# Will this change to a Trainium2 kernel pass its check?

The kernel runs 3 model parts in a row (w2v, aftf, olmo1) on the 8 cores of one Trainium2 chip. It is written with Tile and Bass and kept as a source tree under src/, which a build step joins into one file. The check builds it, runs it in the instruction-level simulator with the race detector on, and compares the outputs with a reference. The source before the change passes.

## The change

~~~diff
--- a/src/aftf/groups.py
+++ b/src/aftf/groups.py
@@ -1,7 +1,7 @@
 from types import SimpleNamespace
 from src.aftf.config import BA, BM, BUP, EPS, GA, GM, MINE
 ENTER = SimpleNamespace(T=MINE, at=0, z="zg2", h="x1_s", vec="vec2", gain=GA, bias=BA, banks=(4, 5))
-PROJECT = SimpleNamespace(T=MINE, mix="mix2_d", w=("wo2a", "wo2b"), bias_row=None, halves=(0, 2), xb="xC", x="xC", z="zg2", scratch="stg2", row=1, eps=EPS, after="bd2")
+PROJECT = SimpleNamespace(T=MINE, mix="mix2_d", w=("wo2a", "wo2b"), bias_row=None, sums=(0, 1), turned=(2, 3), turn="turnC", xb="xC", x="xC", z="zg2", scratch="stg2", row=1, eps=EPS, after="bd2")
 def stripe(h):
     return SimpleNamespace(
         T=32, at=32 * h, z="zg2", h=f"h2_s{h}", vec="vec2", gain=GM, bias=BM, banks=((4, 5), (0, 2))[h], hd=f"h2_d{h}", wup="wup2", hid=f"hid2_{h}", bup=BUP,
--- a/src/aftf/plan.py
+++ b/src/aftf/plan.py
@@ -20,6 +20,7 @@
     "rden": (114 * KB, (128, 512), F32, 10, 10),
     "mix2_s": (119 * KB, (128, 8, 64), BF16, 10, 12),
     "mix2_d": (120 * KB, (128, 8, 64), BF16, 10, 12),
+    "turnC": (115 * KB, (128, 2, 256), BF16, 12, 12),
     "xC": (110 * KB, (64, 1024), F32, 8, 15),
     "zg2": (205 * KB, (64, 1024), BF16, 8, 15),
     **{f"h2_s{h}": (124 * KB + 512 + 512 * h, (128, 8, 32), BF16, 12, 14) for h in range(2)},
--- a/src/common/project.py
+++ b/src/common/project.py
@@ -1,31 +1,37 @@
 from src.common import norms
 from src.common.section import section
 from src.common.types import ACTF, ALU
-def matmuls(K, p, loads=()):
-    nc, a, T = K.nc, K.A, p.T
-    mix, ws = a[p.mix], [a[n] for n in p.w]
+def run(K, p, loads=()):
+    nc, a, T, ident = K.nc, K.A, p.T, K.A["ident"]
+    mix, ws, turn, x, xb, sc = a[p.mix], [a[n] for n in p.w], a[p.turn], a[p.x], a[p.xb], a[p.scratch][0 : p.T, p.row, :]
     with section(K, "project_" + p.x) as s:
-        for half, bank in enumerate(p.halves):
-            ps, cols = a.bank(bank)[0:T, :], slice(512 * half, 512 * half + 512)
-            if p.bias_row:
-                nc.tensor.matmul(ps, lhsT=a["ones"][0:1, 0:T], rhs=a[p.bias_row][0:1, cols], start=True, stop=False)
-                s.last(s.pe, a["ones"], a[p.bias_row])
-            for r in range(8):
-                mm = nc.tensor.matmul(ps, lhsT=mix[:, r, :], rhs=ws[r * len(ws) // 8][:, r % (8 // len(ws)), cols], start=r == 0 and not p.bias_row, stop=r == 7)
-                if half == r == 0:
-                    K.stream.put(K, s, loads, s.pe.tick(mm))
-            s.free(s.pe.tick(mm), a.pair[bank // 2])
-        s.last(s.pe, mix, *ws)
-def statistics(K, p):
-    nc, a, T = K.nc, K.A, p.T
-    x, xb, sc = a[p.x], a[p.xb], a[p.scratch][0:T, p.row, :]
-    with section(K, "stats_" + p.x) as s:
-        for half, bank in enumerate(p.halves):
-            ps, cols = a.bank(bank), slice(512 * half, 512 * half + 512)
-            s.dve.wait(s.dve.tick(nc.vector.tensor_tensor(out=x[:, cols], in0=xb[:, cols], in1=ps[0:T, :], op=ALU.add)))
-            s.last(s.dve, a.pair[bank // 2])
+        copied = []
+        for half, (clock, copy) in enumerate(((s.dve, nc.vector.tensor_copy), (s.act, nc.scalar.copy))):
+            ps = a.bank(p.sums[half])[:, 0 : 4 * T]
+            for j in range(4):
+                out, cols = ps[:, T * j : T * j + T], slice(512 * half + 128 * j, 512 * half + 128 * j + 128)
+                if p.bias_row:
+                    nc.tensor.matmul(out, lhsT=a[p.bias_row][0:1, cols], rhs=a["ones"][0:1, 0:T], start=True, stop=False)
+                    s.last(s.pe, a["ones"], a[p.bias_row])
+                for r in range(8):
+                    w = ws[r * len(ws) // 8][:, r % (8 // len(ws)), cols]
+                    mm = nc.tensor.matmul(out, lhsT=w, rhs=mix[:, r, :], start=r == 0 and not p.bias_row, stop=r == 7)
+                    if half == j == r == 0:
+                        K.stream.put(K, s, loads, s.pe.tick(mm))
+            clock.wait(s.pe.tick(mm))
+            copied.append(clock.tick(copy(turn[:, half, :], ps)))
+            s.last(clock, turn, a.pair[p.sums[half] // 2])
+        for half in range(2):
+            ps, cols = a.half(p.turned[half])[0:T, 0:512], slice(512 * half, 512 * half + 512)
+            s.pe.wait(copied[half])
+            for j in range(4):
+                mm = nc.tensor.transpose(ps[:, 128 * j : 128 * j + 128], turn[:, half, T * j : T * j + T], ident[:, :])
+            s.dve.wait(s.pe.tick(mm))
+            s.dve.wait(s.dve.tick(nc.vector.tensor_tensor(out=x[:, cols], in0=xb[:, cols], in1=ps, op=ALU.add)))
+            s.last(s.dve, a.pair[p.turned[half] // 2])
             ready = s.dve.tick(nc.vector.bn_stats(out=sc[:, 2 + 6 * half : 8 + 6 * half], in_=x[:, cols]))
         norms.rstd(s, nc, sc, p.eps, a["power"][0:T, 0:1], norms.mean_var(s, nc, sc, ready))
+        s.last(s.pe, mix, turn, ident, *ws)
         s.last(s.dve, x, xb)
         s.last(s.pool, a["power"], a[p.scratch])
 def norm(K, p):
--- a/src/schedule.py
+++ b/src/schedule.py
@@ -39,8 +39,7 @@
         attend.steps(K, both, 12, rest, head=lambda s: w2v_enter.tiles(K, s))
         scatter(K, "mixA_d", "mixA_s")
         attend.steps(K, both, 3, rest, kept=attend.FLIPS, loads={0: olmo1_load.gate_up(K, "up_l0", "up_h0", "up_l1")})
-        project.matmuls(K, A)
-        project.statistics(K, A)
+        project.run(K, A)
         aftf_load.columns(K)
         project.norm(K, A)
         project.columns(K, A)
@@ -65,9 +64,8 @@
         project.columns(K, aftf_groups.ENTER)
         x1 = gather(K, "x1_d", "x1_s", later=True)
         enter.residual(K, a["yA"])
-        project.matmuls(K, B)
+        project.run(K, B)
         near.weigh(K)
-        project.statistics(K, B)
         near.flip(K)
         project.norm(K, B)
         project.columns(K, B)
@@ -79,8 +77,7 @@
         olmo1_fold.run(K, "gate", 0)
         tables.load(K, ACTF.Gelu_apprx_tanh)
         mlp.run(K, B, (0, 1), loads=aftf_load.late(K, 1))
-        project.matmuls(K, P, aftf_load.up(K) + aftf_load.down(K))
-        project.statistics(K, P)
+        project.run(K, P, aftf_load.up(K) + aftf_load.down(K))
         project.norm(K, P)
         mlp.run(K, B, (2,))
         for p in (C, D):
--- a/src/w2v/groups.py
+++ b/src/w2v/groups.py
@@ -4,7 +4,7 @@
 def names(g, banks):
     n = g.name
     return SimpleNamespace(
-        T=g.mine, mix=f"mix{n}_d", w=("wo1",), bias_row="bo1", halves=((0, 2), (6, 7))["AB".index(n)], xb=f"x{n}b", x="x" + n, z="zg", h=f"h{n}_s", scratch="stg1", row="AB".index(n), vec="vec1", gain=GM, bias=BM, eps=EPS,
+        T=g.mine, mix=f"mix{n}_d", w=("wo1",), bias_row="bo1", sums=((0, 1), (6, 7))["AB".index(n)], turned=((2, 3), (0, 1))["AB".index(n)], turn="turn" + n, xb=f"x{n}b", x="x" + n, z="zg", h=f"h{n}_s", scratch="stg1", row="AB".index(n), vec="vec1", gain=GM, bias=BM, eps=EPS,
         after="bd1", banks=banks, hd=f"h{n}_d", wup="wup1", hid="hid" + n, bup=BUP, wdn="wdn1", ps=f"p{n}_s", pd=f"p{n}_d", y="y" + n, at=0,
     )
 GROUP = {"A": names(A, (5, 7)), "B": names(B, (4, 5))}
--- a/src/w2v/plan.py
+++ b/src/w2v/plan.py
@@ -44,6 +44,8 @@
     **{f"pB_d{h}": (143 * KB + 6144 * h, (128, 8, 384), BF16, 11, 13) for h in range(2)},
     "yA": (193 * KB, (64, 1024), BF16, 8, 10),
     "yB": (195 * KB, (96, 1024), BF16, 13, 14),
+    "turnA": (112 * KB, (128, 2, 256), BF16, 4, 7),
+    "turnB": (159 * KB, (128, 2, 384), BF16, 8, 8),
     "rows0": (22 * KB, (1, 2304), BF16, 0, 0),
     "rows1": (27 * KB, (1, 2688), BF16, 0, 1),
     "vec0": (198 * KB + 576, (128, 18), F32, 0, 2),
~~~

## Review

Nothing has been read yet beyond the change itself, which swaps the matmul operands in project.py and adds the tiles turnA, turnB and turnC. Which files make up src/, and where would placement, banks and waits be set?

~~~text
$ wc -l src/*
    1 src/NAME
    3 src/aftf/config.py
   18 src/aftf/enter.py
   10 src/aftf/groups.py
   32 src/aftf/load.py
   60 src/aftf/mix.py
   31 src/aftf/near.py
   39 src/aftf/plan.py
  206 src/build.py
   29 src/common/arena.py
   17 src/common/consts.py
   22 src/common/context.py
   40 src/common/exchange.py
   31 src/common/finish.py
   56 src/common/mlp.py
   19 src/common/norms.py
   64 src/common/project.py
   40 src/common/section.py
   14 src/common/stores.py
   26 src/common/stream.py
    5 src/common/tables.py
    5 src/common/types.py
   13 src/common/vectors.py
   10 src/common/warm.py
    6 src/main.py
    2 src/olmo1/config.py
   50 src/olmo1/down.py
   26 src/olmo1/enter.py
   18 src/olmo1/fold.py
   26 src/olmo1/gateup.py
   21 src/olmo1/load.py
   21 src/olmo1/plan.py
  141 src/schedule.py
    8 src/shards.py
  127 src/w2v/attend.py
   22 src/w2v/config.py
  137 src/w2v/enter.py
   10 src/w2v/groups.py
   38 src/w2v/load.py
   57 src/w2v/plan.py
  115 src/w2v/qkv.py
 1616 total
~~~

The listing gave the files and showed arena.py and section.py under src/common as candidates for placement and waits. How does arena.py place tiles, define banks and split pairs and halves?

~~~text
$ cat -n src/common/arena.py | sed -n '1,29p'
1	from src.common.types import BF16, F32
2	SIZE = 207 * 1024
3	PAIRS = 4
4	ROOT = {"y0_root": [1280, 1024], "y1_root0": [256, 1024], "y1_root1": [256, 1024], "y2_root": [256, 2048]}
5	def width(shape, dtype):
6	    n = 4 if dtype == F32 else 2
7	    for d in shape[1:]:
8	        n *= d
9	    return n
10	def check(plan):
11	    rows = [(o, o + width(s, t), a, b, n) for n, (o, s, t, a, b) in plan.items()]
12	    for i, (lo, hi, a, b, n) in enumerate(rows):
13	        assert hi <= SIZE and lo % 32 == 0, f"{n} ends at {hi}"
14	        for lo2, hi2, a2, b2, n2 in rows[:i]:
15	            assert hi <= lo2 or hi2 <= lo or b < a2 or b2 < a, f"{n} and {n2} share bytes in stages {max(a, a2)}..{min(b, b2)}"
16	class Arena:
17	    def __init__(self, nc, slab, plan):
18	        check(plan)
19	        base = nc.lookup_mloc(slab).addr
20	        self.t = {n: nc.alloc_sbuf_tensor_at(n, list(s), t, offset=base + o) for n, (o, s, t, _, _) in plan.items()}
21	        for name, shape in ROOT.items():
22	            self.t[name] = nc.dram_tensor(name, shape, BF16)
23	        self.pair = [nc.alloc_psum_tensor(f"pair{i}", [128, 2, 512], F32) for i in range(PAIRS)]
24	    def __getitem__(self, name):
25	        return self.t[name]
26	    def bank(self, i):
27	        return self.pair[i // 2][:, i % 2, :]
28	    def half(self, i):
29	        return self.pair[i // 2][:, i % 2, :].bitcast(BF16)
~~~

The listing gave section.py 40 lines. How does a section record waits, ticks, last uses and frees of tiles and bank pairs?

~~~text
$ cat -n src/common/section.py | sed -n '1,40p'
1	from contextlib import contextmanager
2	ENGINES = ("tensor", "scalar", "vector", "gpsimd")
3	def whole(t):
4	    return t[tuple(slice(None) for _ in t.shape)]
5	class Clock:
6	    def __init__(self, section, engine, sem):
7	        self.section, self.engine, self.sem, self.n, self.seen = section, engine, sem, 0, {}
8	    def tick(self, step):
9	        step.then_inc(self.sem, 1)
10	        self.n += 1
11	        return self, self.n
12	    def wait(self, *marks):
13	        for clock, n in marks:
14	            if clock.section is self.section and self.seen.get(clock, 0) < n:
15	                self.seen[clock] = n
16	                self.engine.wait_ge(clock.sem, n)
17	class Section:
18	    def __init__(self, nc, sems, done):
19	        self.done, self.at_end, self.loads = done, {}, {}
20	        self.sp = Clock(self, nc.sync, None)
21	        self.clocks = [Clock(self, getattr(nc, e), sem) for e, sem in zip(ENGINES, sems)]
22	        self.pe, self.act, self.dve, self.pool = self.clocks
23	    def free(self, mark, *tensors):
24	        self.done.setdefault((mark[0].sem, mark[1]), []).extend(map(whole, tensors))
25	    def last(self, clock, *tensors):
26	        for t in tensors:
27	            self.at_end[clock, t.name] = t
28	    def close(self):
29	        for (clock, _), t in self.at_end.items():
30	            self.free((clock, clock.n), t)
31	        for c in self.clocks:
32	            if c.n:
33	                self.done.setdefault((c.sem, c.n), [])
34	@contextmanager
35	def section(K, name):
36	    done = {}
37	    with K.nc.named_scope(name), K.tc.tile_critical(name=name, done=done):
38	        s = Section(K.nc, K.sems, done)
39	        yield s
40	        s.close()
~~~

The change adds turnA and turnB to this plan. Which tiles of the w2v plan lie at the bytes of turnA and turnB, and in which phases?

~~~text
$ cat -n src/w2v/plan.py | sed -n '1,57p'
1	from src.common.types import BF16, F32
2	KB = 1024
3	PLAN = {
4	    **{f"xt{t}": ((46 + 2 * t) * KB, (128, 1024), BF16, 0, 0) for t in range(5)},
5	    "xe1": (56 * KB, (80, 1024), BF16, 0, 0),
6	    "sq": (147 * KB + 512, (128, 4, 1024), BF16, 0, 0),
7	    "h0_s": (58 * KB, (128, 8, 80), BF16, 0, 1),
8	    "h0_0": (0, (128, 8, 640), BF16, 0, 2),
9	    "h0_1": (10 * KB, (128, 8, 640), BF16, 0, 2),
10	    "wq1": (121 * KB, (128, 8, 128), BF16, 0, 2),
11	    "wk1": (123 * KB, (128, 8, 128), BF16, 0, 2),
12	    "wv1": (125 * KB, (128, 8, 128), BF16, 0, 2),
13	    "vT": (190 * KB, (128, 640), BF16, 1, 2),
14	    "qA": (135 * KB, (128, 512), BF16, 0, 6),
15	    "qB": (136 * KB, (128, 768), BF16, 0, 6),
16	    "kT0": (137 * KB + 512, (128, 1280), BF16, 0, 6),
17	    "kT1": (156 * KB + 256, (128, 1280), BF16, 0, 7),
18	    "v": (140 * KB, (128, 10, 128), BF16, 0, 6),
19	    "p0": (142 * KB + 512, (128, 640), BF16, 2, 6),
20	    "p1": (142 * KB + 1792, (128, 640), BF16, 2, 6),
21	    "p2": (142 * KB + 3072, (128, 640), BF16, 2, 6),
22	    "p3": (142 * KB + 4352, (128, 640), BF16, 2, 6),
23	    **{f"pT{i}": ((181 * KB, 147 * KB + 512)[i // 2] + 4480 * (i % 2), (128, 5, 448), BF16, 2, 6) for i in range(4)},
24	    "wo1": (70 * KB, (128, 8, 1024), BF16, 0, 7),
25	    "wup1": (86 * KB, (128, 8, 512), BF16, 0, 9),
26	    "wdn1": (94 * KB, (128, 4, 1024), BF16, 0, 11),
27	    "xA": (102 * KB, (64, 1024), F32, 0, 8),
28	    "xB": (106 * KB, (96, 1024), F32, 0, 13),
29	    "xAb": (110 * KB, (64, 1024), BF16, 0, 5),
30	    "xBb": (195 * KB, (96, 1024), BF16, 0, 9),
31	    "mixA_s": (114 * KB, (128, 8, 64), BF16, 2, 4),
32	    "mixA_d": (115 * KB, (128, 8, 64), BF16, 0, 4),
33	    "mixB_s": (116 * KB, (128, 8, 96), BF16, 3, 7),
34	    "mixB_d": (117 * KB + 512, (128, 8, 96), BF16, 0, 7),
35	    "hA_s": (121 * KB, (128, 8, 64), BF16, 4, 6),
36	    "hB_s": (122 * KB, (128, 8, 96), BF16, 7, 9),
37	    "hA_d": (127 * KB, (128, 8, 512), BF16, 0, 6),
38	    "hB_d": (143 * KB, (128, 8, 768), BF16, 7, 9),
39	    "hidA": (159 * KB, (128, 4, 512), BF16, 6, 6),
40	    "hidB": (159 * KB, (128, 4, 768), BF16, 9, 11),
41	    **{f"pA_s{h}": (165 * KB + 4096 * h, (128, 8, 256), BF16, 6, 7) for h in range(2)},
42	    **{f"pA_d{h}": (173 * KB + 4096 * h, (128, 8, 256), BF16, 0, 8) for h in range(2)},
43	    **{f"pB_s{h}": (181 * KB + 6144 * h, (128, 8, 384), BF16, 12, 13) for h in range(2)},
44	    **{f"pB_d{h}": (143 * KB + 6144 * h, (128, 8, 384), BF16, 11, 13) for h in range(2)},
45	    "yA": (193 * KB, (64, 1024), BF16, 8, 10),
46	    "yB": (195 * KB, (96, 1024), BF16, 13, 14),
47	    "rows0": (22 * KB, (1, 2304), BF16, 0, 0),
48	    "rows1": (27 * KB, (1, 2688), BF16, 0, 1),
49	    "vec0": (198 * KB + 576, (128, 18), F32, 0, 2),
50	    "vec1": (197 * KB, (128, 40), F32, 0, 13),
51	    "bo1": (66 * KB, (1, 1024), BF16, 0, 7),
52	    "bd1": (68 * KB, (96, 1024), BF16, 0, 13),
53	    "st1": (62 * KB + 512, (128, 6, 16), F32, 0, 1),
54	    "stg1": (197 * KB + 768, (128, 2, 16), F32, 4, 13),
55	    "att1": (63 * KB, (128, 22, 4), F32, 2, 6),
56	    "zg": (64 * KB, (96, 1024), BF16, 4, 7),
57	}
~~~

The change adds turnC at 115 KB to this plan. Which tiles of the aftf plan lie near it in phase 12?

~~~text
$ cat -n src/aftf/plan.py | sed -n '1,39p'
1	from src.common.types import BF16, F32
2	KB = 1024
3	PLAN = {
4	    "pos": (42 * KB, (128, 4, 512), BF16, 2, 9),
5	    "nearT": (156 * KB + 256, (128, 1280), BF16, 8, 10),
6	    "wq2": (22 * KB, (128, 8, 128), BF16, 6, 10),
7	    "wk2": (24 * KB, (128, 8, 128), BF16, 6, 10),
8	    "wv2": (20 * KB, (128, 8, 128), BF16, 6, 10),
9	    "wup2": (26 * KB, (128, 8, 512), BF16, 12, 14),
10	    "wdn2": (34 * KB, (128, 4, 1024), BF16, 12, 14),
11	    "wo2a": (165 * KB, (128, 4, 1024), BF16, 8, 12),
12	    "wo2b": (173 * KB, (128, 4, 1024), BF16, 9, 12),
13	    "x1_s": (123 * KB + 512, (128, 8, 64), BF16, 8, 10),
14	    "x1_d": (135 * KB, (128, 8, 512), BF16, 7, 10),
15	    "heT": (62 * KB, (128, 512), BF16, 10, 10),
16	    "hvT": (63 * KB, (128, 512), BF16, 10, 10),
17	    "sig": (64 * KB, (128, 512), BF16, 10, 10),
18	    "heN": (65 * KB, (128, 4, 128), BF16, 10, 10),
19	    "hvN": (66 * KB, (128, 4, 128), BF16, 10, 10),
20	    "rden": (114 * KB, (128, 512), F32, 10, 10),
21	    "mix2_s": (119 * KB, (128, 8, 64), BF16, 10, 12),
22	    "mix2_d": (120 * KB, (128, 8, 64), BF16, 10, 12),
23	    "xC": (110 * KB, (64, 1024), F32, 8, 15),
24	    "zg2": (205 * KB, (64, 1024), BF16, 8, 15),
25	    **{f"h2_s{h}": (124 * KB + 512 + 512 * h, (128, 8, 32), BF16, 12, 14) for h in range(2)},
26	    **{f"h2_d{h}": ((127 + 4 * h) * KB, (128, 8, 256), BF16, 10, 14) for h in range(2)},
27	    **{f"hid2_{h}": ((155 + 2 * h) * KB, (128, 4, 256), BF16, 14, 14) for h in range(2)},
28	    **{f"p2_{h}_s{j}": ((165 + 8 * h + 2 * j) * KB, (128, 8, 128), BF16, 14, 15) for h in range(2) for j in range(2)},
29	    **{f"p2_{h}_d{j}": ((169 + 8 * h + 2 * j) * KB, (128, 8, 128), BF16, 13, 15) for h in range(2) for j in range(2)},
30	    "y2": (42 * KB, (64, 1024), BF16, 15, 17),
31	    "bo2": (199 * KB, (64, 1024), BF16, 2, 8),
32	    "bd2": (201 * KB, (64, 1024), BF16, 2, 15),
33	    "vec2": (197 * KB + 160, (128, 40), F32, 0, 15),
34	    "rows20": (159 * KB, (1, 2432), BF16, 0, 5),
35	    "rows21": (165 * KB, (1, 2560), BF16, 0, 5),
36	    "stg2": (197 * KB + 512, (128, 3, 16), F32, 4, 15),
37	    "negmax": (198 * KB + 512, (128, 8), F32, 0, 10),
38	    "bkrow": (198 * KB + 128, (1, 128), BF16, 0, 10),
39	}
~~~

The change replaces matmuls and statistics by run at three places of the schedule. In which phases do these calls stand, and what stands around them?

~~~text
$ cat -n src/schedule.py | sed -n '1,80p'
1	from src.aftf import enter, mix, near
2	from src.aftf import groups as aftf_groups
3	from src.aftf import load as aftf_load
4	from src.aftf import plan as aftf_plan
5	from src.common import arena, consts, exchange, finish, mlp, project, stores, tables, warm
6	from src.common.context import Kernel
7	from src.common.types import ACTF
8	from src.olmo1 import down, gateup
9	from src.olmo1 import enter as olmo1_enter
10	from src.olmo1 import fold as olmo1_fold
11	from src.olmo1 import load as olmo1_load
12	from src.olmo1 import plan as olmo1_plan
13	from src.w2v import attend, load, qkv
14	from src.w2v import enter as w2v_enter
15	from src.w2v import config as w2v
16	from src.w2v import plan as w2v_plan
17	from src.w2v.groups import GROUP
18	PLAN = {**consts.PLAN, **w2v_plan.PLAN, **aftf_plan.PLAN, **olmo1_plan.PLAN}
19	def run(tc, ins, outs):
20	    nc = tc.nc
21	    with nc.sbuf_tensor("arena", [128, arena.SIZE // 4], arena.F32) as slab:
22	        K = Kernel(tc, ins, outs, arena.Arena(nc, slab, PLAN))
23	        with tc.manual_schedule():
24	            stages(K)
25	def stages(K):
26	    a, load_ = K.A, K.stream.issue
27	    A, B, (C, D), P = GROUP["A"], GROUP["B"], aftf_groups.STRIPES, aftf_groups.PROJECT
28	    load_(K, "first", load.first(K))
29	    load.entered(K)
30	    consts.make(K)
31	    qkv.zeros(K)
32	    load_(K, "late_rows", load.late_rows(K) + aftf_load.rows(K))
33	    K.read_rank()
34	    with exchange.round_of(K, 5, "h0_1", "mixA_d", "hA_d", "pA_d0", "pA_d1"):
35	        w2v_enter.rows_first(K)
36	        gather(K, "h0_1", "h0_s")
37	        both = attend.Attend(K, (w2v.A, w2v.B))
38	        rest = qkv.Rest(K, load.project(K) + load.kept(K) + load.up(K) + load.down(K) + load.after(K) + aftf_load.positions(K) + aftf_load.after(K) + olmo1_load.vectors(K))
39	        attend.steps(K, both, 12, rest, head=lambda s: w2v_enter.tiles(K, s))
40	        scatter(K, "mixA_d", "mixA_s")
41	        attend.steps(K, both, 3, rest, kept=attend.FLIPS, loads={0: olmo1_load.gate_up(K, "up_l0", "up_h0", "up_l1")})
42	        project.matmuls(K, A)
43	        project.statistics(K, A)
44	        aftf_load.columns(K)
45	        project.norm(K, A)
46	        project.columns(K, A)
47	        gather(K, "hA_d", "hA_s")
48	        attend.steps(K, both, 5, rest)
49	        tables.load(K, ACTF.Gelu_apprx_tanh)
50	        olmo1_load.cast(K)
51	        mlp.run(K, A, range(4), range(4), dve=False, loads=olmo1_load.gate_up(K, "up_h1") + aftf_load.early(K) + olmo1_load.gate_up(K, "gate_l0"))
52	        olmo1_fold.run(K, "up", 0)
53	        olmo1_fold.run(K, "up", 1)
54	        scatter(K, "pA_d0", "pA_s0")
55	        project.bias(K, A)
56	        mlp.run(K, A, downs=range(4, 8), dve=False)
57	        pA = scatter(K, "pA_d1", "pA_s1", later=True)
58	        attend.steps(K, both, 6, rest, loads={4: aftf_load.late(K, 0)})
59	        pA()
60	    with exchange.round_of(K, 6, "mixB_d", "x1_d", "hB_d", "mix2_d", "h2_d0", "h2_d1"):
61	        scatter(K, "mixB_d", "mixB_s")
62	        finish.run(K, A, ("stg2", 0))
63	        warm.run(K, 9)
64	        enter.run(K, a["yA"])
65	        project.columns(K, aftf_groups.ENTER)
66	        x1 = gather(K, "x1_d", "x1_s", later=True)
67	        enter.residual(K, a["yA"])
68	        project.matmuls(K, B)
69	        near.weigh(K)
70	        project.statistics(K, B)
71	        near.flip(K)
72	        project.norm(K, B)
73	        project.columns(K, B)
74	        x1()
75	        gather(K, "hB_d", "hB_s")
76	        project.bias(K, B)
77	        mix.run(K, olmo1_load.gate_up(K, "gate_h0"))
78	        scatter(K, "mix2_d", "mix2_s")
79	        olmo1_fold.run(K, "gate", 0)
80	        tables.load(K, ACTF.Gelu_apprx_tanh)
~~~

The plans place turnA at 112 to 113 KB beside xAb (ends 112 KB), turnB at 159 KB and turnC at 115 KB. Open hazards: olmo1 tiles at those bytes; banks 1 and 3 (A, P) and 0 and 1 (B), formerly untouched. Which banks does attend use and keep across project A?

~~~text
$ cat -n src/w2v/attend.py | sed -n '1,75p'
1	from src.common.section import section
2	from src.common.types import ACTF, ALU, AX
3	from src.w2v.config import BLOCK
4	from src.w2v.load import BV
5	def units(g, b):
6	    q0, n = g.spans[b]
7	    return [(g, b, e, q0 + 128 * i, 128 * i) for i in range(n // 128) for e in range(2)] + [(g, b, None, q0 + n - 64, n - 64)]
8	def pieces(g, b):
9	    q, end = g.spans[b][0], sum(g.spans[b])
10	    while q < end:
11	        stop = min(end, (q // 256 + 1) * 256)
12	        yield q - g.spans[b][0], q // 256, q % 256 // 32, (stop - q) // 32
13	        q = stop
14	FLIPS = (4, 6)
15	BREAK = 2
16	class Attend:
17	    def __init__(self, K, groups):
18	        self.K, self.s, self.i = K, None, 0
19	        first, second = ([u for b in range(2) for u in units(g, b)] for g in groups)
20	        self.todo = first + [None] * BREAK + second
21	        self.exps, self.scaled, self.flipped, self.copied, self.mixed = [], [], [], [], []
22	    def into(self, s):
23	        self.s = s
24	    def ends(self, i):
25	        if not 0 <= i < len(self.todo) or not self.todo[i]:
26	            return False
27	        after = self.todo[i + 1] if i + 1 < len(self.todo) else None
28	        return not after or after[:2] != self.todo[i][:2]
29	    def at(self, i):
30	        return self.todo[i] if 0 <= i < len(self.todo) else None
31	    def step(self, rest=None):
32	        K, s, i, n = self.K, self.s, self.i, len(self.todo)
33	        if self.at(i - 4):
34	            self.copied.append(copy(K, s, self.todo[i - 4], i - 4, *self.flipped[i - 4]))
35	        elif 0 <= i - 4 < n:
36	            self.copied.append(self.copied[-1])
37	        if rest:
38	            rest.go(s, i, 0)
39	        if self.at(i):
40	            self.exps.append(weigh(K, s, self.todo[i], i, self.exps[-2:-1], [m for m, _ in self.flipped[i - 4 : i - 3]]))
41	        elif i < n:
42	            self.exps.append(self.exps[-1])
43	        if rest:
44	            rest.go(s, i, 1)
45	        if self.at(i - 3):
46	            self.flipped.append(flip(K, s, i - 3, FLIPS[(i - 3) % 2], self.scaled[i - 3], self.copied[-2:-1]))
47	        elif 0 <= i - 3 < n:
48	            self.flipped.append((self.flipped[-1][0], FLIPS[(i - 3) % 2]))
49	        if rest:
50	            rest.go(s, i, 2)
51	        if self.at(i - 1):
52	            self.scaled.append(scale(K, s, i - 1, self.exps[i - 1]))
53	        elif 0 <= i - 1 < n:
54	            self.scaled.append(self.scaled[-1])
55	        for j, late in ((i - 5, True), (i - 4, False)):
56	            if self.ends(j) and (self.todo[j][0].name == "B" and self.todo[j][1] == 0) == late:
57	                self.mixed.append(mix(K, s, *self.todo[j][:2], self.copied[-2:], self.mixed[-1:]))
58	        self.i += 1
59	def weigh(K, s, unit, i, pair_free, p_free):
60	    nc, a = K.nc, K.A
61	    g, b, e, q0, _ = unit
62	    q, pair, p, att = a["q" + g.name], a.pair[i % 2], a[f"p{i % 4}"], a["att1"]
63	    st = att[:, i, :]
64	    s.pe.wait(*pair_free)
65	    for half in range(2):
66	        c = BLOCK * b + 320 * half
67	        for e1 in (0, 1) if e is None else (e,):
68	            rows, kT = slice(64 * e1, 64 * e1 + 64), a[f"kT{e1}"]
69	            out, cols = (pair[rows, half, 0:320], slice(q0, q0 + 64)) if e is None else (pair[:, half, 0:320], slice(q0, q0 + 128))
70	            step = nc.tensor.matmul(out, lhsT=q[:, cols], rhs=kT[:, c : c + 320], start=True, stop=True)
71	    s.dve.wait(s.pe.tick(step))
72	    top = s.dve.tick(nc.vector.tensor_reduce(out=st[:, 0:1], in_=pair[:, :, 0:320], axis=AX.XY, op=ALU.max, negate=True))
73	    s.act.wait(top, *p_free)
74	    out = p[:, :].rearrange("p (h c) -> p h c", h=2)
75	    s.last(s.pe, q, a["kT0"], a["kT1"])
~~~

The first part of attend.py ends at line 75. What do its remaining lines do with banks, kept flips and waits?

~~~text
$ cat -n src/w2v/attend.py | sed -n '76,127p'
76	    s.last(s.act, pair, att, p)
77	    return s.act.tick(nc.scalar.activation(out=out, in_=pair[:, :, 0:320], func=ACTF.Exp, bias=st[:, 0:1], scale=1.0, accum_out=st[:, 1:2]))
78	def scale(K, s, i, ready):
79	    nc, p, att = K.nc, K.A[f"p{i % 4}"], K.A["att1"]
80	    st = att[:, i, :]
81	    s.dve.wait(ready)
82	    s.dve.wait(s.dve.tick(nc.vector.reciprocal(st[:, 2:3], st[:, 1:2])))
83	    s.last(s.dve, p, att)
84	    return s.dve.tick(nc.vector.tensor_scalar(out=p[:, :], in0=p[:, :], scalar1=st[:, 2:3], scalar2=None, op0=ALU.mult))
85	def flip(K, s, i, bank, ready, bank_free):
86	    nc, p, ps = K.nc, K.A[f"p{i % 4}"], K.A.half(bank)
87	    s.pe.wait(ready, *bank_free)
88	    for r in range(5):
89	        step = nc.tensor.transpose(ps[:, 128 * r : 128 * r + 128], p[:, 128 * r : 128 * r + 128], K.A["ident"][:, :])
90	    s.last(s.pe, p, K.A["ident"], K.A.pair[bank // 2])
91	    return s.pe.tick(step), bank
92	def copy(K, s, unit, i, ready, bank):
93	    nc, a = K.nc, K.A
94	    _, b, e, _, c = unit
95	    cols = a.half(bank)[:, 0:640].rearrange("p (r t) -> p r t", r=5)
96	    clock, put = (s.dve, nc.vector.tensor_copy) if i % 4 == 3 else (s.act, nc.scalar.copy)
97	    clock.wait(ready)
98	    for e1 in (0, 1) if e is None else (e,):
99	        pT, n = a[f"pT{2 * b + e1}"], 64 if e is None else 128
100	        step = put(pT[:, :, c : c + n], cols[:, :, 64 * e1 : 64 * e1 + 64] if e is None else cols)
101	        s.last(clock, pT, a.pair[bank // 2])
102	    return clock.tick(step)
103	def mix(K, s, g, b, ready, bank_free):
104	    nc, a, n = K.nc, K.A, g.spans[b][1]
105	    out, mixed = a.bank(5)[:, 0:n], a[f"mix{g.name}_s"]
106	    s.pe.wait(*ready, *bank_free)
107	    for r in range(5):
108	        for e in range(2):
109	            rows, pT = slice(64 * e, 64 * e + 64), a[f"pT{2 * b + e}"]
110	            step = nc.tensor.matmul(out[rows, :], lhsT=a["v"][:, 5 * b + r, rows], rhs=pT[:, r, 0:n], start=r == 0, stop=r == 4)
111	            s.last(s.pe, pT, a["v"])
112	    s.dve.wait(s.pe.tick(step))
113	    for c, h, s0, ns in pieces(g, b):
114	        dst, src = mixed[:, s0 : s0 + ns, 32 * h : 32 * h + 32], out[:, c : c + 32 * ns].rearrange("p (s i) -> p s i", i=32)
115	        step = nc.vector.tensor_scalar(out=dst, in0=src, scalar1=a["vec1"][:, BV : BV + 1], scalar2=None, op0=ALU.add)
116	    s.last(s.dve, mixed, a["vec1"], a.pair[2])
117	    return s.dve.tick(step)
118	def steps(K, attend, n, rest=None, kept=FLIPS[:1], head=None, loads={}):
119	    with section(K, f"attend{attend.i}") as s:
120	        if head:
121	            head(s)
122	        attend.into(s)
123	        for i in range(n):
124	            attend.step(rest)
125	            if i in loads:
126	                K.stream.put(K, s, loads[i], (s.pe, s.pe.n))
127	    assert len(attend.copied) == len(attend.flipped) or attend.flipped[-1][1] in kept, "the transposes of a paused unit would be lost"
~~~

Attend keeps transposes only in banks 4 and 6 (FLIPS) over the pause and project A uses 0 to 3, so that is closed. The w2v and aftf plans show no other tile at the bytes of the three turn tiles in their stages. Does the olmo1 plan place a tile there?

~~~text
$ cat -n src/olmo1/plan.py | sed -n '1,21p'
1	from src.common.types import BF16, F32
2	KB = 1024
3	AT = {"gate_l0": (0, 3, 16), "gate_l1": (8, 4, 16), "up_l0": (46, 3, 16), "up_l1": (54, 3, 16), "up_h0": (26, 3, 6), "up_h1": (34, 6, 6), "gate_h0": (181, 10, 11), "gate_h1": (70, 13, 15)}
4	DOWN = {"dn00": (70, 16), "dn01": (78, 13), "dn10": (165, 16), "dn11": (26, 16)}
5	PLAN = {
6	    **{n: (o * KB, (128, 4, 1024), BF16, since, until) for n, (o, since, until) in AT.items()},
7	    **{n: (o * KB, (128, 2, 2048), BF16, since, 17) for n, (o, since) in DOWN.items()},
8	    **{f"ft{i}": ((16 + 2 * i) * KB, (128, 1024), BF16, 6, 15) for i in range(2)},
9	    "z3_s": (67 * KB, (128, 8, 32), BF16, 15, 16),
10	    "z3_d": (135 * KB, (128, 8, 256), BF16, 11, 16),
11	    **{f"hid3_s{q}": ((62 + q) * KB, (128, 2, 256), BF16, 16, 17) for q in range(4)},
12	    "sg0": (193 * KB, (128, 256), F32, 16, 16),
13	    "sg1": (194 * KB, (128, 256), F32, 16, 16),
14	    "y1T": (66 * KB, (128, 256), BF16, 15, 17),
15	    **{f"p3_s{h}": ((102 + o) * KB, (128, 8, n), BF16, 17, 17) for h, (o, n) in enumerate(((0, 256), (4, 128), (6, 128)))},
16	    **{f"p3_d{h}": ((127 + o) * KB, (128, 8, n), BF16, 16, 17) for h, (o, n) in enumerate(((0, 256), (4, 128), (6, 128)))},
17	    **{f"y3T{h}": (66 * KB + o, (128, n), BF16, 17, 17) for h, (o, n) in enumerate(((512, 256), (1024, 128), (1280, 128)))},
18	    **{f"y3_{h}": ((121 + o) * KB, (32, n), BF16, 17, 17) for h, (o, n) in enumerate(((0, 1024), (2, 512), (3, 512)))},
19	    "vec3": (197 * KB + 320, (128, 16), F32, 0, 15),
20	    "vec3_b": (197 * KB + 384, (128, 16), BF16, 0, 5),
21	}
~~~

The olmo1 plan leaves the turn bytes free: none of its tiles reaches 112 to 113, 115 to 116 or 159 to 160.5 KB. Run for P stands between mlp.run(B, (0, 1)) and mlp.run(B, (2,)). Does mlp keep sums in banks 0 to 3 between these sections, and which banks does it use?

~~~text
$ cat -n src/common/mlp.py | sed -n '1,56p'
1	from src.common.section import section
2	from src.common.types import ACTF
3	def chunks(T):
4	    n = 8 if 8 * T <= 512 else 4
5	    return [(r, n) for r in range(0, 8, n)]
6	class Banks:
7	    def __init__(self, K, s):
8	        self.K, self.s, self.i, self.emptied = K, s, 0, []
9	    def take(self, n):
10	        self.s.pe.wait(*self.emptied[-2:-1] if self.i > 1 else ())
11	        self.i += 1
12	        return self.K.A.bank(6 + (self.i - 1) % 2)[:, 0:n]
13	    def give(self, mark):
14	        self.emptied.append(mark)
15	        return mark
16	def up(K, s, p, banks, tiles):
17	    nc, a, T = K.nc, K.A, p.T
18	    h, w, hid = a[p.hd], a[p.wup], a[p.hid]
19	    for j in tiles:
20	        for r0, nr in chunks(T):
21	            ps = banks.take(nr * T)
22	            for k in range(8):
23	                cols = h[:, r0 : r0 + nr, T * k : T * k + T]
24	                mm = nc.tensor.matmul(ps, lhsT=w[:, k, 128 * j : 128 * j + 128], rhs=cols, start=k == 0, stop=k == 7)
25	            s.act.wait(s.pe.tick(mm))
26	            b, out = a[p.vec][:, p.bup + j : p.bup + j + 1], hid[:, j, r0 * T : r0 * T + nr * T]
27	            s.last(s.pe, h, w)
28	            s.last(s.act, hid, a[p.vec], a.pair[3])
29	            banks.give(s.act.tick(nc.scalar.activation(out=out, in_=ps, func=ACTF.Gelu_apprx_tanh, bias=b)))
30	            yield
31	def down(K, s, p, banks, tiles, dve=True):
32	    nc, a, T = K.nc, K.A, p.T
33	    w, hid = a[p.wdn], a[p.hid]
34	    ready = banks.emptied[-1:]
35	    s.pe.wait(*banks.emptied[-2 * len(chunks(T)) : -len(chunks(T))])
36	    for j in tiles:
37	        for r0, nr in chunks(T):
38	            ps = banks.take(nr * T)
39	            for k in range(4):
40	                s.pe.wait(*ready if k == 3 else ())
41	                mm = nc.tensor.matmul(ps, lhsT=w[:, k, 128 * j : 128 * j + 128], rhs=hid[:, k, r0 * T : r0 * T + nr * T], start=k == 0, stop=k == 3)
42	            e, copy = (s.dve, nc.vector.tensor_copy) if dve and banks.i % 2 == 0 else (s.act, nc.scalar.copy)
43	            e.wait(s.pe.tick(mm))
44	            out = a[f"{p.ps}{j // 4}"]
45	            s.last(s.pe, w, hid)
46	            s.last(e, out, a.pair[3])
47	            banks.give(e.tick(copy(out[:, r0 : r0 + nr, T * (j % 4) : T * (j % 4) + T], ps.rearrange("p (s t) -> p s t", t=T))))
48	            yield
49	def run(K, p, ups=(), downs=(), loads=(), dve=True):
50	    a = K.A
51	    with section(K, f"mlp_{p.hid}_{len(ups)}{len(downs)}") as s:
52	        banks = Banks(K, s)
53	        for steps in (up(K, s, p, banks, ups), down(K, s, p, banks, downs, dve)):
54	            for _ in steps:
55	                if banks.i == 1:
56	                    K.stream.put(K, s, loads, (s.pe, 1))
~~~

mlp.py line 12 takes banks 6 and 7, and lines 29 and 47 empty them within the section, so it holds nothing in banks 0 to 3 over project P. The new sums hold several start groups in one bank before a copy. Does finish.py do so, and turn them by the same transposes?

~~~text
$ cat -n src/common/finish.py | sed -n '1,31p'
1	from src.common.section import section
2	from src.common.types import ALU
3	def run(K, p, stats=None, loads=()):
4	    nc, a, T, ident = K.nc, K.A, p.T, K.A["ident"]
5	    x, y, rows = a[p.x], a[p.y], slice(p.at, p.at + T)
6	    parts = [a[f"{p.pd}{h}"] for h in range(2)]
7	    with section(K, f"finish_{p.y}{p.at}") as s:
8	        summed = []
9	        for h, (e, copy) in enumerate(((s.dve, nc.vector.tensor_copy), (s.act, nc.scalar.copy))):
10	            ps = a.bank(h)[:, 0 : 4 * T]
11	            for r in range(8):
12	                mm = nc.tensor.matmul(ps, lhsT=ident[:, :], rhs=parts[h][:, r, :], start=r == 0, stop=r == 7)
13	            full = s.pe.tick(mm)
14	            e.wait(full)
15	            summed.append(e.tick(copy(parts[h][:, 0, :], ps)))
16	            s.last(e, parts[h], a.pair[0])
17	        for h in range(2):
18	            ps, cols = a.half(2 + h)[rows, 0:512], slice(512 * h, 512 * h + 512)
19	            s.pe.wait(summed[h])
20	            for j in range(4):
21	                mm = nc.tensor.transpose(ps[:, 128 * j : 128 * j + 128], parts[h][:, 0, T * j : T * j + T], ident[:, :])
22	            full = s.pe.tick(mm)
23	            K.stream.put(K, s, loads if h else (), full)
24	            s.dve.wait(full)
25	            done = s.dve.tick(nc.vector.tensor_tensor(out=y[rows, cols], in0=x[rows, cols], in1=ps, op=ALU.add))
26	            if stats:
27	                s.dve.wait(done)
28	                s.dve.tick(nc.vector.bn_stats(out=a[stats[0]][rows, stats[1], 2 + 6 * h : 8 + 6 * h], in_=y[rows, cols]))
29	                s.last(s.dve, a[stats[0]])
30	        s.last(s.pe, *parts, ident)
31	        s.last(s.dve, x, y, a.pair[1])
~~~

The sums of finish.py lines 9 to 15 use one group per bank; lines 17 to 21 put four transposes into a bank. The same question of several groups in one bank can be seen in other passing code. Do the products of qkv.py put several groups into one bank?

~~~text
$ cat -n src/w2v/qkv.py | sed -n '50,115p'
50	        n = self.CHUNKS.get(i, (0, 0))[place] if place < 2 else 0
51	        for _ in range(n):
52	            next(self.pieces)
53	        if not place and i in self.NEEDS:
54	            s.pe.wait(*self.marks)
55	        if place == 2 and i in self.WARM:
56	            bank = 7 if i > 5 else 5
57	            s.pe.wait(*self.free[bank])
58	            warm.matmuls(K, K.A.bank(bank), self.WARM[i])
59	            s.last(s.pe, K.A["ident"], K.A.pair[bank // 2])
60	    def project(self, bank, cols, w, tokens, by, block=1):
61	        ps = self.K.A.bank(bank)[:, cols]
62	        self.s.pe.wait(*self.free[bank])
63	        for k in range(8):
64	            step = self.K.nc.tensor.matmul(ps, lhsT=self.K.A[w][:, k, :], rhs=tokens(k), start=k == 0, stop=k == 7)
65	            if k < 7 and k % by == by - 1:
66	                yield
67	        self.full = self.s.pe.tick(step)
68	        self.s.last(self.s.pe, self.K.A[w], self.K.A[f"h0_{block}"])
69	    def ready(self, bank, mark):
70	        self.free[bank] = [mark]
71	        self.s.last(mark[0], self.K.A.pair[bank // 2])
72	        self.marks.append(mark)
73	    def all(self):
74	        K, h0, h1 = self.K, self.h0, self.h1
75	        first, rest = (lambda k: h1[:, :, 80 * k : 80 * k + 64]), (lambda k: h1[:, :, 80 * k + 64 : 80 * k + 80])
76	        five, seven = K.A.bank(5), K.A.bank(7)
77	        yield from self.project(7, slice(0, 512), "wk1", first, 2)
78	        K.stream.put(K, self.s, self.loads, self.full)
79	        self.ready(7, keys(K, self.s, self.s.act, BLOCK, 512, seven, self.full))
80	        yield
81	        yield from self.project(5, slice(0, 128), "wk1", rest, 8)
82	        yield
83	        yield from self.project(5, slice(128, 320), "wq1", lambda k: self.some(k, 1), 8)
84	        keys(K, self.s, self.s.dve, BLOCK + 512, 128, five[:, 0:128], self.full)
85	        self.ready(5, queries(K, self.s, "A", 320, 192, five[:, 128:320], self.full))
86	        yield
87	        yield from self.project(7, slice(0, 512), "wv1", first, 2)
88	        self.transposed(7, seven, 0, 512)
89	        yield
90	        yield from self.project(5, slice(0, 128), "wv1", rest, 8)
91	        self.transposed(5, five[:, 0:128], 512, 128)
92	        yield
93	        s, vT, ps = self.s, K.A["vT"], K.A.half(7)[:, 0:640]
94	        s.pe.wait(*self.free[5], *self.free[7])
95	        for t in range(5):
96	            step = K.nc.tensor.transpose(ps[:, 128 * t : 128 * t + 128], vT[:, 128 * t : 128 * t + 128], K.A["ident"][:, :])
97	        s.last(s.pe, vT, K.A["ident"])
98	        s.last(s.act, vT)
99	        self.ready(7, valued(K, s, s.act, 5, 5, ps, s.pe.tick(step)))
100	        yield
101	        yield from self.project(7, slice(0, 320), "wq1", lambda k: parity(h0[:, k, :], 0), 3, block=0)
102	        self.ready(7, queries(K, self.s, "B", 0, 320, seven[:, 0:320], self.full))
103	        yield
104	        yield from self.project(7, slice(0, 192), "wq1", lambda k: self.some(k, 0), 8)
105	        yield
106	        yield from self.project(7, slice(192, 320), "wq1", lambda k: h1[:, 6:8, 80 * k : 80 * k + 64], 8)
107	        yield
108	        yield from self.project(7, slice(320, 448), "wq1", rest, 8)
109	        self.ready(7, queries(K, self.s, "B", 320, 448, seven[:, 0:448], self.full))
110	        yield
111	    def some(self, k, odd):
112	        return self.h1[:, 0:6, 80 * k : 80 * k + 64].rearrange("p r (i two) -> p r i two", two=2)[:, :, :, odd]
113	    def transposed(self, bank, ps, c, n):
114	        self.s.act.wait(self.full)
115	        self.ready(bank, self.s.act.tick(self.K.nc.scalar.copy(self.K.A["vT"][:, c : c + n], ps)))
~~~

qkv.py lines 81 to 85 put closed groups into separate columns of bank 5. Whether the one-row bias product after a full one in the same bank is a collision was not shown and stays open. Does the changed kernel pass?

## Verdict

1. The change makes the projection weight-stationary: PE writes transposed sums, DVE copies one half and ACT the other into a BF16 turn tile, PE transposes back, DVE adds. Matmuls and statistics become one section.
2. SBUF: turnA is at 112 to 113 KB, above xAb (ends 112) and before xC's stages; turnB at 159 to 160.5 KB in stage 8, between hidA (6) and hidB (9); turnC at 115 to 116 KB, after rden (10) and mixA_d (4). arena.py line 15 passes. The section lists turn under PE, DVE and ACT.
3. Formerly the done marks ordered PE before statistics. Now explicit waits do: each copy waits for its last product, transposes for copied[half], the add for the transposes. Banks of sums and turned differ, so no bank has two unordered engines.
4. Held banks: attend keeps only FLIPS (4, 6) over A, which uses 0 to 3. B uses 6, 7, 0, 1 after attention; mlp empties 6 and 7 inside its section.
5. Each semaphore belongs to one engine; ACT gains one tick. near.weigh follows the merged section.
6. PSUM groups in a bank are closed before the next start. finish.py turns BF16 halves the same way. Shapes 4T equal 256 and 384.
7. Open, weighed as small: bias product after a full product in one bank, and BF16 rounding against an unread tolerance; likely both harmless.

Forecast: passes.

## The check

~~~text
tile_stack_w2v_aftf_olmo1.py: 39 modules, 1456 lines
Relative error of output 0 in the simulator: 3.752e-03
Relative error of output 1 in the simulator: 5.040e-03
Relative error of output 2 in the simulator: 6.097e-03
1 passed
~~~

## What the pass rests on

The check passed with relative errors of at most 6.097e-03, so the BF16 turn tile is accurate enough. The wait that matters most is likely PE's wait on copied[half], the sole order inside the section from the copies to the transposes. Does the kernel fail when that wait alone is taken away?

In project.run the line s.pe.wait(copied[half]) guards the turn tile: DVE writes half 0 and ACT half 1, and PE reads both in the transposes. Between two instructions of the same section Tile inserts no wait, and the DVE wait on PE's last tick holds DVE's add and what DVE does after it, not PE's transposes. Without the line, PE's transposes do not wait for the copies. The race detector should report turnA in project A, the first such section, between a copy and a transpose; the ACT half, whose sum ends just before, is likely unwritten at the read.

~~~diff
--- a/src/common/project.py
+++ b/src/common/project.py
@@ -23,7 +23,6 @@
             s.last(clock, turn, a.pair[p.sums[half] // 2])
         for half in range(2):
             ps, cols = a.half(p.turned[half])[0:T, 0:512], slice(512 * half, 512 * half + 512)
-            s.pe.wait(copied[half])
             for j in range(4):
                 mm = nc.tensor.transpose(ps[:, 128 * j : 128 * j + 128], turn[:, half, T * j : T * j + T], ident[:, :])
             s.dve.wait(s.pe.tick(mm))
~~~

The build succeeds; the run stops with a RaceCondition on turnA between a copy and a PE transpose in project_xA, most likely DVE's half 0, before any comparison of outputs.

~~~text
tile_stack_w2v_aftf_olmo1.py: 39 modules, 1455 lines
E   concourse.bass_interp.WorkerRaceCondition: Worker process crashed during simulation: 1 (exit code 1), 2 (exit code 1), 3 (exit code 1), 5 (exit code 1), 6 (exit code 1)
E   Worker 1 raised bass_rust.RaceCondition: Single-core race (core 0)
E   READ(timed_kernel/turnA_153) without proper synchronization with prior op WRITE(timed_kernel/turnA_153) which is DVE instruction #95, but this READ is only synchronized with DVE instructions through #91.
E   Prior Instruction I-1153 : DVE TensorCopy wait:S[steps_scalar]>=47 out=[dt.bfloat16@timed_kernel/turnA_153_set:[[512, 128], [1, 256]]] in=[dt.float32@pair0_set:[[1024, 128], [1, 256]]]  update:S[steps_vector]++1 layer=timed_kernel/project_xA
E   Current Instruction I-1192 :  PE Matmult out=[dt.bfloat16@pair1_set:[[2048, 64], [1, 128]]] in=[dt.bfloat16@timed_kernel/ident_94_set:[[128, 128], [1, 128]], dt.bfloat16@timed_kernel/turnA_153_set:[[512, 128], [1, 64]]] start_tensor_calc=True stop_tensor_calc=True is_transpose=True tile_size=(128, 64) tile_position=(0, 0)  layer=timed_kernel/project_xA
E   Prior WRITE AP: PhysicalAccessPattern(ap=[[512, 128], [1, 256]], offset=0, dtype=dt.bfloat16, dynamic_ap_info=None, memref='timed_kernel/turnA_153', memsetref='timed_kernel/turnA_153_set', shape_register=None, bass_ap=None)
E   Current READ AP: PhysicalAccessPattern(ap=[[512, 128], [1, 64]], offset=0, dtype=dt.bfloat16, dynamic_ap_info=None, memref='timed_kernel/turnA_153', memsetref='timed_kernel/turnA_153_set', shape_register=None, bass_ap=None)
E   Shadow view of prior WRITE:775
E   Shadow view of current READ:808
E   Prior Instruction Traceback:
E     File "test_sim_stack_w2v_aftf_olmo1.py", line 1161, in test_tile_stack_w2v_aftf_olmo1
E       _rtest()
E     File "test_sim_stack_w2v_aftf_olmo1.py", line 867, in test_tile_stack_w2v_aftf_olmo1
E       _ret = tile_stack_w2v_aftf_olmo1_kernel(tc, ins, outs)
E     File "src/main.py:6, in tile_stack_w2v_aftf_olmo1_kernel
E       schedule__run(tc, ins, outs)
E     File "src/schedule.py:24, in schedule__run
E       schedule__stages(K)
E     File "src/schedule.py:42, in schedule__stages
E       common_project__run(K, A)
E     File "src/common/project.py:22, in common_project__run
E       copied.append(clock.tick(copy(turn[:, half, :], ps)))
E   Current Instruction Traceback:
E     File "test_sim_stack_w2v_aftf_olmo1.py", line 1161, in test_tile_stack_w2v_aftf_olmo1
E       _rtest()
E     File "test_sim_stack_w2v_aftf_olmo1.py", line 867, in test_tile_stack_w2v_aftf_olmo1
E       _ret = tile_stack_w2v_aftf_olmo1_kernel(tc, ins, outs)
E     File "src/main.py:6, in tile_stack_w2v_aftf_olmo1_kernel
E       schedule__run(tc, ins, outs)
E     File "src/schedule.py:24, in schedule__run
E       schedule__stages(K)
E     File "src/schedule.py:42, in schedule__stages
E       common_project__run(K, A)
E     File "src/common/project.py:27, in common_project__run
E       mm = nc.tensor.transpose(ps[:, 128 * j : 128 * j + 128], turn[:, half, T * j : T * j + T], ident[:, :])
E   caused by RuntimeError: in instruction I-1192: OpDebugInfo(OpDebugInfoData { op_name: None, tensorizer_id: None, filename: Some("tile_stack_w2v_aftf_olmo1.py"), lineno: Some(613), bass_funcname: Some("common_project__run"), kernel_name: Some("test_tile_stack_w2v_aftf_olmo1:timed_kernel/project_xA"), 
E   (The other workers' errors are in this exception's `raised`, and on stderr.)
1 failed
~~~

## Why

In src/common/project.py, DVE copies half 0 of the sums into the turn tile and ACT copies half 1; s.pe.wait(copied[half]) holds each half's PE transposes until its copy has ticked. With that line the check passed. With it alone removed, the run stopped with a RaceCondition on turnA in project_xA: a transpose read half 0 without synchronization with DVE's TensorCopy. The report bears out the wait for half 0 in project A; ACT's half, turnB and turnC do not appear in it, and neither placement nor bank choice was varied.

The pattern of these runs: where copies by DVE and ACT feed PE transposes within one section, as already in src/common/finish.py before the change, the versions whose PE waits for each copy's tick passed, and the one without that wait in project.run raced.

Read before the verdict: src/common/arena.py:1-29, src/common/section.py:1-40, src/w2v/plan.py:1-57, src/aftf/plan.py:1-39, src/schedule.py:1-80, src/w2v/attend.py:1-75, src/w2v/attend.py:76-127, src/olmo1/plan.py:1-21, src/common/mlp.py:1-56, src/common/finish.py:1-31, src/w2v/qkv.py:50-115.
